# Will this change to a Trainium2 kernel pass its check?

The kernel runs 3 model parts in a row (falcon, hunyuan, whisper) on the 8 cores of one Trainium2 chip. It is written with Tile and Bass and kept as a source tree under src/, which a build step joins into one file. The check builds it, runs it in the instruction-level simulator with the race detector on, and compares the outputs with a reference. The source before the change passes.

## The change

~~~diff
--- a/src/common/layout.py
+++ b/src/common/layout.py
@@ -32,7 +32,7 @@
     wmod01=R2, bm01r=R2 + 11264, wqkv=R2 + 16896, bqkvr=R2 + 28512, cond=R2 + 29568, hrows=R2 + 29920,
     bqkv=R2 - 1056, sq=R2 - 1568, ss=R2 - 1184, hT=R2, zn=R2 + 30048, wmod2=R3, z=R3 + 5632,
     w_o=R1, w_cq=R0, w_co=R2, qT=R4, kT=R4 + 3072, V=R4 + 6144, pt=R4 + 8288, mix=R4 + 22112,
-    memx=R3 + 9856, wckv=R5 + 8192,
+    memx=R0 + 8128, wckv=R5 + 8192,
     wmod345=R0, p=R4, cpt=R4 + 4096, mix2=R4 + 7168, mix2T=R4 + 9984, q2=R4 + 12096, x2b=R4 + 13632, csq=R4 + 15744,
     qc=R5, cT=R5 + 3072, x2rows=R5 + 5184, rall=R5 + 8000, x2tok=R5 + 11072, cAll=R3,
     w_up=R1, part=R1 + 16896, w_down=R0, gate=R0 + 16896, hid=R0 + 22528,
@@ -44,7 +44,6 @@
     condT=(5,), modps=(6, 7, 3), b01ps=(5,), bqkvps=(6,), turnh=(4,), turnv=(6,),
     tp=(4, 5, 6, 7),
     se=(0, 1, 2, 0, 1, 5), s=(0, 1), st=(2, 4), row=(7,), pv=(6,),
-    ttp=(0, 1), kv=(4, 5), tkn=(6,),
     xot=(1, 2), mxt=(3,), acc=(0, 1, 2),
     cacc=(0, 1), cs=(3, 4, 7, 3, 0, 1, 4, 7), css=(2,), ctp=(5,), cpv=(6,), m2t=(2,), coacc=(0, 1, 7),
     mean=(3,), var=(4,), gps=(5, 6, 5), bps=(7,), xps=(6, 7),
@@ -81,7 +80,7 @@
     _apart("hunyuan's first weights beside falcon's down phase", down + FALCON_KEPT + first)
     x = [(FALCON["outbuf"], FALCON["outbuf"] + 24 * KB)]
     x.append((FALCON["outbuf"] + 24 * KB, FALCON["outbuf"] + 32 * KB))
-    norm = _of(HUNYUAN, hT=16896, zn=4096, z=4224, wmod2=5632, w_o=30976, memx=4096, wckv=5632, qT=8288)
+    norm = _of(HUNYUAN, hT=16896, zn=4096, z=4224, wmod2=5632, w_o=30976, wckv=5632, qT=8288)
     first = [span for span in first if span[1] <= R2 + 29920]
     first = [span for span in first if span[0] >= R2 + 16896 or span[1] <= R2]
     _apart("hunyuan's x beside its first stages", x + norm + first + EARLY + HUNYUAN_KEPT)
--- a/src/falcon/down.py
+++ b/src/falcon/down.py
@@ -48,7 +48,7 @@
     def plan(rank):
         return [Move.of(ALL_ENGINES if i == 1 else NEAR_ENGINES, part[:], [(rank ^ i, k.recv[s][:, i - 1, :])])]
     lag = 3.0 if s < NS - 1 else 16.0
-    c = k.send(name + ".send", lambda: k.exchange.deliver(plan, "all", [k.recv[s][:, i - 1, :]]), [b], 8, lag)
+    k.sent[s, i] = c = k.send(name + ".send", lambda: k.exchange.deliver(plan, "all", [k.recv[s][:, i - 1, :]]), [b], 8, lag)
     add = lambda: nc.vector.tensor_tensor(rest[:], rest[:], k.recv[s][:, i - 1, :], ALU.add)
     return op(name + ".add", {"dve": (dve_us(DC), add)}, [c, *waits], 50 + s)
 def plan_down(k, s):
@@ -57,7 +57,7 @@
     add = lambda: nc.vector.tensor_tensor(rest[:], k.x2[s][:], k.b_down[:], ALU.add)
     k.down_base[s] = got = k.ops(tag)(f"{tag}.base", {"dve": (0.6, add)}, [k.hid_ready[s][0]], 50 + s)
     for i, bank in ((1, "acc"), (2, "s0"), (3, "acc")):
-        k.down_added[s] = got = _plan_for_peer(k, s, i, bank, rest, [got])
+        got = _plan_for_peer(k, s, i, bank, rest, [got])
     return _plan_own(k, s, "s1", rest, [got])
 def make_outbuf(k):
     k.outbuf = [Rows(k.at("outbuf", [P, 8, DC], BF, f"outbuf{s}", plus=8 * s * KB)) for s in range(NS)]
--- a/src/falcon/plan.py
+++ b/src/falcon/plan.py
@@ -51,7 +51,7 @@
     tiles = receive()
     k.exchange.open(Block([*k.recv, *k.outbuf, *tiles], 3 * NS + NS + 1 + len(tiles)))
     loaded = k.load("guest", *plan_first(), [k.up_read[3][3]], prio=70)
-    k.here, k.stored, k.down_base, k.down_pe, k.down_added = {}, {}, {}, {}, {}
+    k.here, k.stored, k.down_base, k.down_pe, k.sent = {}, {}, {}, {}, {}
     for s in range(NS):
         plan_gather(k, s, plan_down(k, s))
         if s < NS - 1:
--- a/src/hunyuan/ahead.py
+++ b/src/hunyuan/ahead.py
@@ -3,9 +3,11 @@
 from src.hunyuan.attention import alloc_attention, max_of, scores_of
 from src.hunyuan.config import D, E, KT, NT, SL
 from src.common.weights import rows_along, rows_apart
-from src.hunyuan.cross import plan_text
+from src.hunyuan.cross import (
+    alloc_text, plan_text, text_bias, text_gain, text_gained, text_kv, text_turn, text_turned,
+)
 from src.hunyuan.mod import matvec_steps, mod_finish, plan_wmod, silu_steps
-from src.hunyuan.oproj import square
+from src.hunyuan.oproj import load_own_rows, square
 from src.hunyuan.qkv import (
     alloc_heads, alloc_norm, alloc_stats, ln_apply, qk_out, qk_turn, qkv_bias, qkv_matmul, rms_apply, rms_scale,
     stats_steps, turn_steps,
@@ -53,8 +55,31 @@
             done = op(f"{tag}.{n}.out", {engine: (us_out, out)}, [first], 4, closes=[first], scope="h_" + tag)
             turned[t0 // 2].append(done)
     projected = plan_qkv(k, f, op, turned, bias)
-    return plan_loads(k, f, turned[NT // 2 - 1], projected)
-def plan_loads(k, f, turned, projected):
+    settled = f.settle("settle_parts", "all", f.sent[3, 3], 8.0, 8.5)
+    last, text = plan_loads(k, f, turned[NT // 2 - 1], projected, settled)
+    plan_text_kv(k, op, text, settled)
+    return last
+def plan_text_kv(k, op, loaded, settled):
+    at = lambda name, engine, us, emit, deps, prio, **kw: op(
+        f"h_text.{name}", {engine: (us, emit)}, deps, prio, scope="h_text", **kw)
+    memory = at("alloc", "dve", 0.1, lambda: alloc_text(k), [settled], 4)
+    turned, normed = [], []
+    for g in range(2):
+        tp = Later(lambda: k.bank("tp", [128, 4, 256], BF, name="ttp"))
+        a = at(f"turn{g}", "pe", 0.55, lambda g=g, tp=tp: text_turn(k, g, tp.open()), [loaded, memory], 59, opens="tp")
+        turned.append(at(f"turned{g}", "dve", 0.65, lambda g=g, tp=tp: text_turned(k, g, tp), [a], 5, closes=[a]))
+    for i in range(2):
+        kv, cell = Later(lambda: k.bank("tp", [128, 2, SL], F32, name="kv")), {}
+        def scale(i=i, cell=cell):
+            cell["ss"] = rms_scale(k, k.kz[i][:])
+        a = at(f"kv{i}", "pe", 1.45, lambda i=i, kv=kv: text_kv(k, i, kv.open()), turned, 59, opens="tp")
+        b = at(f"bias{i}", "dve", 0.6, lambda i=i, kv=kv: text_bias(k, i, kv), [a], 5, closes=[a])
+        c = at(f"rms{i}", "act", 0.9, scale, [b], 5)
+        normed.append(at(f"norm{i}", "dve", 0.3, lambda i=i, cell=cell: rms_apply(k, k.kz[i][:], cell["ss"], k.kn[i][:]), [c], 5))
+    tq = Later(lambda: k.bank("tp", [128, 2, 2, 128], BF, name="tkn"))
+    a = at("gain", "pe", 0.3, lambda: text_gain(k, tq.open()), normed, 59, opens="tp")
+    at("gained", "act", 0.75, lambda: text_gained(k, tq), [a], 5, closes=[a])
+def plan_loads(k, f, turned, projected, settled):
     def w_o():
         k.wo = square(k, "w_o", lambda src: rows_along(src, KT))
         k.stream.section("w_o", [k.wo.loads()])
@@ -69,13 +94,14 @@
         k.stream.section("w_co", [k.wco.loads()])
     def text():
         k.stream.section("text", [plan_text(k)])
-    last = f.stored[2][1]
+    last, ops = f.stored[2][1], {}
     for name, size, emit, free in (
-        ("small", 0.6, small, [f.down_pe[3, 2]]), ("w_o", 4.0, w_o, []), ("text", 1.2, text, [f.down_added[3]]),
+        ("small", 0.6, small, [f.down_pe[3, 2]]), ("text", 1.2, text, []), ("w_o", 4.0, w_o, []),
+        ("own_rows", 0.3, lambda: load_own_rows(k, k.nc.sync), [settled]),
         ("w_cq", 4.0, w_cq, [*turned, f.down_pe[3, 0]]), ("w_co", 4.0, w_co, [projected]),
     ):
-        last = f.load("h_" + name, size, emit, [last, *free], prio=61)
-    return last
+        last = ops[name] = f.load("h_" + name, size, emit, [last, *free], prio=61)
+    return last, ops["text"]
 def plan_qkv(k, f, op, turned, bias):
     def alloc():
         alloc_norm(k)
--- a/src/hunyuan/cross.py
+++ b/src/hunyuan/cross.py
@@ -7,7 +7,7 @@
 from src.common.tensor import accumulate, chain, turn
 from src.common.weights import rows_along
 from src.hunyuan.config import D, D_TXT, E, H, HALF, KT, M_TXT, OWN, SL
-from src.hunyuan.qkv import by_head, rms_apply, rms_scale
+from src.hunyuan.qkv import by_head
 def plan_text(k):
     k.memx = k.at("memx", [128, 2, D_TXT], BF)
     k.wckv = k.at("wckv", [128, 2, 8, SL], BF)
@@ -15,35 +15,28 @@
         Load(k.memx, [(k.memx[:], k.ins["mem"].rearrange("(t p) n -> p t n", p=128))]),
         Load(k.wckv, [(k.wckv[:, i, :, :], rows_along(k.ins[n], 8)) for i, n in enumerate(("w_ck", "w_cv"))]),
     ]
+def text_turn(k, g, tp):
+    mem = lambda kk: [k.memx[:, i, 4 * g + kk::8] for i in range(2)]
+    turn_chunks(k.nc, tp, range(4), mem, k.ident)
+def text_turned(k, g, tp):
+    copy(k.nc, DVE, k.memT[:, 4 * g:4 * g + 4, :], tp[:])
+def text_kv(k, i, kv):
+    chain(k.nc, kv[:], [(k.memT[:, kt, block(i)], k.wckv[:, :, kt, :]) for kt in range(8)])
+def text_bias(k, i, kv):
+    nc = k.nc
+    nc.vector.tensor_tensor(k.kz[i][:], by_head(kv[:, 0, :]), by_head(k.bckv[:, 0:SL]), ALU.add)
+    nc.vector.tensor_tensor(k.vc[:, i, :, 0:E], by_head(kv[:, 1, :]), by_head(k.bckv[:, SL:2 * SL]), ALU.add)
+def text_gain(k, tq):
+    turn(k.nc, [(tq[0:E, h, i, :], k.kn[i][:, h, :]) for i in range(2) for h in range(2)], k.ident)
+def text_gained(k, tq):
+    scale(k.nc, ACT, k.kc[0:E, :, :].rearrange("p h (i k) -> p h i k", i=2), tq[0:E, :, :, :], k.gk[0:E, 1:2])
+def alloc_text(k):
+    k.memT = k.keep("memT", [128, 8, M_TXT], BF, "early")
+    k.kz, k.kn = ([k.keep(f"{name}{i}", [128, 2, E], dtype, "early") for i in range(2)] for name, dtype in (("kz", F32), ("kn", BF)))
+    k.kc = k.keep("kc", [128, 2, M_TXT], BF, "early")
+    k.vc = k.keep("vc", [128, 2, 2, E + 1], BF, "early")
+    k.nc.vector.memset(k.vc[:, :, :, E:E + 1], 1.0)
 @scoped
-def text_turn(k):
-    nc = k.nc
-    k.memT = k.keep("memT", [128, 8, M_TXT], BF, "early")
-    for g in range(2):
-        tp = k.bank("ttp", [128, 4, 256], BF)
-        mem = lambda kk: [k.memx[:, i, 4 * g + kk::8] for i in range(2)]
-        turn_chunks(nc, tp, range(4), mem, k.ident)
-        copy(nc, DVE, k.memT[:, 4 * g:4 * g + 4, :], tp[:])
-@scoped
-def text_kv(k, i):
-    nc = k.nc
-    kv = k.bank("kv", [128, 2, SL], F32)
-    chain(nc, kv[:], [(k.memT[:, kt, block(i)], k.wckv[:, :, kt, :]) for kt in range(8)])
-    z = k.z.next()
-    kv = kv[:].rearrange("p a (h e) -> p (a h) e", e=E)
-    nc.vector.tensor_tensor(z[:], kv, by_head(k.bckv[:]), ALU.add)
-    nc.gpsimd.tensor_copy(k.vc[:, i, :, 0:E], z[:, 2:4, :])
-    k.kz[i] = z
-@scoped
-def text_norm(k, i):
-    k.kn[i], z = k.keep(f"kn{i}", [128, 2, E], BF, "early"), k.kz[i][:, 0:2, :]
-    rms_apply(k, z, rms_scale(k, z), k.kn[i][:])
-@scoped
-def text_gain(k):
-    nc = k.nc
-    tq = k.bank("tkn", [128, 2, 2, 128], BF)
-    turn(nc, [(tq[0:E, h, i, :], k.kn[i][:, h, :]) for i in range(2) for h in range(2)], k.ident)
-    scale(nc, ACT, k.kc[0:E, :, :].rearrange("p h (i k) -> p h i k", i=2), tq[0:E, :, :, :], k.gk[0:E, 1:2])
 def text_share(k):
     k.exchange.broadcast(k.Kall[0:E], k.kc[0:E], repeat="R p h k -> S p R h k")
     k.exchange.broadcast(k.Vall[:], k.vc[:], repeat="R p t h e -> S p R t h e")
--- a/src/hunyuan/plan.py
+++ b/src/hunyuan/plan.py
@@ -7,13 +7,12 @@
 from src.hunyuan.config import D, E, H, HALF, HID, HT, KT, M_TXT, NT, OWN, SL
 from src.hunyuan.context import warm_pe
 from src.hunyuan.cross import (
-    alloc_cross, co_part, cq_group, cq_norm, cross_scores, cross_turn, cross_values, text_gain, text_kv,
-    text_norm, text_share, text_turn, turn_mix2,
+    alloc_cross, co_part, cq_group, cq_norm, cross_scores, cross_turn, cross_values, text_share, turn_mix2,
 )
 from src.hunyuan.ffn import alloc_ffn, prepare_up, up_first, up_second
 from src.hunyuan.mod import mod_finish, mod_matvec, plan_wmod
 from src.hunyuan.norm2 import centre, deviation, gate_rows, own_gate, residual_rows, split_gate
-from src.hunyuan.oproj import load_own_rows, o_group, residual_base, square, turn_mix
+from src.hunyuan.oproj import o_group, residual_base, turn_mix
 from src.hunyuan.qkv import plan_wqkv
 from src.hunyuan.vectors import plan_early_vectors, turn_vectors
 def plan_first(k):
@@ -31,17 +30,13 @@
     k.mixg = [k.keep(f"mixg{hf}", [HALF, 8, SL], BF, "early") for hf in range(2)]
     k.m2, k.m345 = (k.keep(f"mall{n}", [128, 8, n]) for n in (11, 33))
     k.exchange.open(Block([k.m2, k.Kall, k.Vall, *k.mixg], 5))
-    k.kn, k.kz = {}, {}
-    load_own_rows(k, nc.sync)
     k.cols = [block(j) for j in range(33)]
     part2 = k.keep("part2", [128, 11])
-    k.kc = k.keep("kc", [128, 2, M_TXT], BF, "early")
-    k.vc = k.keep("vc", [128, 2, 2, E + 1], BF, "early")
-    nc.vector.memset(k.vc[:, :, :, E:E + 1], 1.0)
     def second():
         mod_matvec(k, k.wm2, k.cols[0:KT], part2[:])
         k.exchange.broadcast(k.m2[:], part2[:], repeat="R p t -> S p R t")
-    self_attention(k, second, lambda: text_turn(k))
+        text_share(k)
+    self_attention(k, second, lambda: turn_vectors(k))
 def to_x1(k):
     nc = k.nc
     nc.scalar.preload_act_table_set("natural_log_exp_and_others")
@@ -50,18 +45,11 @@
     k.x1b = k.keep("x1b", [128, KT, OWN], BF, "early")
     k.mixT = k.keep("mixT", [128, KT, OWN], BF, "early")
     k.u = k.ring("u", [128, 4, OWN], F32, 2, "early")
-    text_kv(k, 0)
-    text_norm(k, 0)
-    text_kv(k, 1)
-    text_norm(k, 1)
-    turn_vectors(k)
     mod_finish(k, k.m2[:], k.modT[:, 0:KT], k.vecT[:, 0:KT])
     residual_base(k)
     turn_mix(k, 0)
     warm_pe(k, 3, 7)
     turn_mix(k, 1)
-    text_gain(k)
-    text_share(k)
     for g in range(0, KT, 4):
         o_group(k, g)
 def to_x2(k):
~~~

## Review

The diff moves memx from R3 + 9856 to R0 + 8128 and drops memx from the _apart list in src/common/layout.py. Which tensors share the bytes at R0 + 8128 in the layout tables, what are their sizes, and which groups of tensors does the file check for overlap?

~~~text
$ cat -n src/common/layout.py | sed -n '1,80p'
1	KB = 1024
2	END = 207 * KB + 512
3	SHARED = (209920, END)
4	FALCON = dict(
5	    w_up0=0, w_up1=16 * KB,
6	    x_late=0,
7	    h_in=16 * KB,
8	    w_o=32 * KB,
9	    mix_in=48 * KB,
10	    outbuf=32 * KB,
11	    own=76 * KB,
12	    h2=64 * KB,
13	    x2=80 * KB,
14	    mix_src=88 * KB,
15	    x=92 * KB, xn=100 * KB, h=108 * KB, w_qkv=124 * KB, v=148 * KB, ka=153 * KB, qa=161 * KB, pt=169 * KB,
16	    mix=181 * KB, junk=182 * KB,
17	    w_up2=92 * KB, w_up3=108 * KB, w_down1=124 * KB, w_down2=140 * KB, recv=156 * KB, part=168 * KB,
18	    rest=181 * KB,
19	)
20	FALCON_KEPT = [(189 * KB, SHARED[0])]
21	FALCON_BANKS = dict(acc=(0, 1), s0=(2,), s1=(3,), st=(4,), pv=(6, 7))
22	R4 = 0
23	R0 = R4 + 24640
24	R5 = R0 + 32768
25	E1 = R5 + 13824
26	R2 = E1 + 21440
27	R1 = R2 + 34144
28	R3 = R1 + 30976
29	E2 = R3 + 16896
30	E3 = E2 + 23904
31	HUNYUAN = dict(
32	    wmod01=R2, bm01r=R2 + 11264, wqkv=R2 + 16896, bqkvr=R2 + 28512, cond=R2 + 29568, hrows=R2 + 29920,
33	    bqkv=R2 - 1056, sq=R2 - 1568, ss=R2 - 1184, hT=R2, zn=R2 + 30048, wmod2=R3, z=R3 + 5632,
34	    w_o=R1, w_cq=R0, w_co=R2, qT=R4, kT=R4 + 3072, V=R4 + 6144, pt=R4 + 8288, mix=R4 + 22112,
35	    memx=R3 + 9856, wckv=R5 + 8192,
36	    wmod345=R0, p=R4, cpt=R4 + 4096, mix2=R4 + 7168, mix2T=R4 + 9984, q2=R4 + 12096, x2b=R4 + 13632, csq=R4 + 15744,
37	    qc=R5, cT=R5 + 3072, x2rows=R5 + 5184, rall=R5 + 8000, x2tok=R5 + 11072, cAll=R3,
38	    w_up=R1, part=R1 + 16896, w_down=R0, gate=R0 + 16896, hid=R0 + 22528,
39	    t4=R4, o=R4 + 5632, xb=R4 + 7168, u3=R4 + 17856, recv=R2, outg=R2 + 16896,
40	)
41	EARLY = [(E1, R2 - 1568), (E2, E3)]
42	HUNYUAN_KEPT = [(E3, SHARED[0])]
43	HUNYUAN_BANKS = dict(
44	    condT=(5,), modps=(6, 7, 3), b01ps=(5,), bqkvps=(6,), turnh=(4,), turnv=(6,),
45	    tp=(4, 5, 6, 7),
46	    se=(0, 1, 2, 0, 1, 5), s=(0, 1), st=(2, 4), row=(7,), pv=(6,),
47	    ttp=(0, 1), kv=(4, 5), tkn=(6,),
48	    xot=(1, 2), mxt=(3,), acc=(0, 1, 2),
49	    cacc=(0, 1), cs=(3, 4, 7, 3, 0, 1, 4, 7), css=(2,), ctp=(5,), cpv=(6,), m2t=(2,), coacc=(0, 1, 7),
50	    mean=(3,), var=(4,), gps=(5, 6, 5), bps=(7,), xps=(6, 7),
51	    up=(0, 1, 2, 3, 4, 5), dn=(0, 1, 2, 3, 4, 0, 1, 2, 3, 4, 0, 1, 2, 3, 4, 0, 1, 0),
52	)
53	WHISPER = dict(memT=R1, w_up=R0, w_down=R2, w_coO=R0 + 22528, w_coC=R0 + 25088)
54	WHISPER_EARLY = [(E1, R2), (E2, E3), (R4 + 9280, R4 + 17856)]
55	WHISPER_BESIDE = [(R3, E2), (R1 + 15360, R1 + 16896), (R5, R5 + 11072), (R4 + 17856, R0), (R0 + 31744, R5),
56	                  (R1 + 25344, R3), (R0 + 16896, R0 + 22528)]
57	WHISPER_BEHIND = [(R1 + 16896, R1 + 25344), (R0 + 26368, R0 + 31744), (R0 + 12800, R0 + 16896), (R4, R4 + 9280),
58	                  (R2 + 12800, R2 + 16896), (R2 + 19712, R1)]
59	WHISPER_KEPT = WHISPER_BESIDE + WHISPER_BEHIND
60	WHISPER_BANKS = dict(
61	    lnA=(5,), hT=(7, 5), b_qkv=(2,), xres=(3,), qk=(6,), v=(7,),
62	    qkT=(5,), qkcT=(7,), s=(6, 5, 7), sPT=(6,), smix=(5,),
63	    memT=(0, 1), kv=(2, 3, 4), kv_late=(6, 7),
64	    x=(5, 6), gram=(7,),
65	    cqrows=(0,), cqgb=(5,), cq=(7,), cqT=(7,), cqcT=(5,),
66	    cs=(0, 3), PT=(0, 3, 1, 4), norm=(0,), co=(2,), coc=(5,),
67	    upgb=(4,), x2t=(7,), up=(0, 1, 2, 3, 4), dn=(7, 5, 0), ln3=(6,), red=(4,),
68	)
69	def _apart(what, spans):
70	    spans = sorted(spans)
71	    for (_, end), (start, _) in zip(spans, spans[1:]):
72	        assert end <= start, (what, end, start)
73	def _of(places, **sizes):
74	    return [(places[key], places[key] + size) for key, size in sizes.items()]
75	def check():
76	    for kept in (FALCON_KEPT, HUNYUAN_KEPT + EARLY, WHISPER_KEPT + WHISPER_EARLY):
77	        _apart("spans of a layer", kept + [SHARED])
78	    down = _of(FALCON, w_up0=32 * KB, outbuf=32 * KB, h2=12 * KB, own=3 * KB, x2=8 * KB, w_down1=32 * KB,
79	               recv=24 * KB, rest=8 * KB)
80	    first = _of(HUNYUAN, wmod01=11264, bm01r=5632, wqkv=11616, bqkvr=1056, cond=352, hrows=192, bqkv=1056, sq=384, ss=128)
~~~

layout.py shows memx moves to 24640 + 8128 = 32768, exactly FALCON outbuf (32 KB), so its 4096 bytes lie inside outbuf0, which line 81's context in the diff names as hunyuan's x; wckv at 65600 lies inside the 12 KB that line 78 counts for h2, 65536 to 77824. In src/hunyuan/ahead.py, which reads of outbuf0 stand before the text load, and which waits order it?

~~~text
$ cat -n src/hunyuan/ahead.py | sed -n '14,93p'
14	def receive(k):
15	    k.start()
16	    k.m01 = k.keep("mall22", [128, 8, 22])
17	    return [k.m01]
18	def plan_ahead(k, f, loaded):
19	    op, send = f.plan.op, f.plan.send
20	    f.plan.add_banks("tp", len(k.memory.banks["tp"]))
21	    alloc_stats(k)
22	    def run(name, steps, deps, prio):
23	        for n, (engine, us, emit) in enumerate(steps):
24	            deps = [op(f"{name}.{n}", {engine: (us, emit)}, deps, prio, scope="h_" + name)]
25	        return deps[0]
26	    def at_once(name, steps, deps, prio):
27	        emit = lambda: [emit() for _, _, emit in steps]
28	        first = op(name, {steps[0][0]: (steps[0][1], emit)}, deps, prio, scope="h_" + name)
29	        return op(name + ".rest", {name: (sum(us + SEM_US for _, us, _ in steps[1:]), lambda: None)}, [first])
30	    part01, k.mod01 = k.keep("part01", [128, 22]), k.keep("mod01", [128, 22])
31	    silu = at_once("silu", silu_steps(k), [loaded], 50.3)
32	    matvec = matvec_steps(k, k.wm01, [slice(t, D, KT) for t in range(KT)], part01[:])
33	    share = at_once("matvec", matvec, [silu], 50.3)
34	    gather = lambda: k.exchange.broadcast(k.m01[:], part01[:], "all", repeat="R p t -> S p R t")
35	    sent = send("send_mod", gather, [share], 6, 5.0)
36	    vectors = at_once("vectors", early_vector_steps(k), [share], 50.4)
37	    heads = at_once("heads", head_vector_steps(k), [vectors], 50.4)
38	    bias = at_once("bias", bias_steps(k), [heads], 50.4)
39	    finish = lambda: mod_finish(k, k.m01[:], k.mod01[:], k.b01[:])
40	    mod = run("mod", [("dve", 0.7, finish)], [sent, vectors], 50.5)
41	    applied = []
42	    for tt in range(NT):
43	        stats = run(f"stats{tt}", stats_steps(k, tt), [f.here[tt // 2]], 51.0 + tt // 2)
44	        apply = lambda tt=tt: ln_apply(k, tt)
45	        applied.append(run(f"apply{tt}", [("dve", 0.6, apply)], [stats, *f.stored[tt // 2]], 51.1 + tt // 2))
46	    turned = {}
47	    for t0 in range(0, NT, 2):
48	        steps, deps, tag = turn_steps(k, t0, t0 + 1), [mod, *applied[t0:t0 + 2]], f"turn{t0}"
49	        turned[t0 // 2] = []
50	        for n in range(0, len(steps), 2):
51	            (pe, us, emit), (engine, us_out, out) = steps[n:n + 2]
52	            first = op(f"{tag}.{n}", {pe: (us, emit)}, deps, 52.5 + 0.1 * t0, opens="tp", scope="h_" + tag)
53	            done = op(f"{tag}.{n}.out", {engine: (us_out, out)}, [first], 4, closes=[first], scope="h_" + tag)
54	            turned[t0 // 2].append(done)
55	    projected = plan_qkv(k, f, op, turned, bias)
56	    return plan_loads(k, f, turned[NT // 2 - 1], projected)
57	def plan_loads(k, f, turned, projected):
58	    def w_o():
59	        k.wo = square(k, "w_o", lambda src: rows_along(src, KT))
60	        k.stream.section("w_o", [k.wo.loads()])
61	    def w_cq():
62	        k.wcq = square(k, "w_cq", rows_apart)
63	        k.stream.section("w_cq", [k.wcq.loads()])
64	    def small():
65	        k.wm2, plan_m2 = plan_wmod(k, "wmod2", 22 * 128, 11 * 128)
66	        k.stream.section("first", [plan_m2, plan_late_vectors(k)])
67	    def w_co():
68	        k.wco = square(k, "w_co", rows_apart)
69	        k.stream.section("w_co", [k.wco.loads()])
70	    def text():
71	        k.stream.section("text", [plan_text(k)])
72	    last = f.stored[2][1]
73	    for name, size, emit, free in (
74	        ("small", 0.6, small, [f.down_pe[3, 2]]), ("w_o", 4.0, w_o, []), ("text", 1.2, text, [f.down_added[3]]),
75	        ("w_cq", 4.0, w_cq, [*turned, f.down_pe[3, 0]]), ("w_co", 4.0, w_co, [projected]),
76	    ):
77	        last = f.load("h_" + name, size, emit, [last, *free], prio=61)
78	    return last
79	def plan_qkv(k, f, op, turned, bias):
80	    def alloc():
81	        alloc_norm(k)
82	        alloc_heads(k)
83	        alloc_attention(k)
84	    ready = op("alloc", {"dve": (1.4, alloc)}, [f.down_pe[3, 3]], 4, scope="h_alloc")
85	    out = {}
86	    for tt in range(NT):
87	        tag, where = f"qkv{tt}", ("s0", "s1")[tt % 2]
88	        at = lambda what, engine, us, emit, deps, prio, tag=tag, **kw: op(
89	            f"h_{tag}.{what}", {engine: (us, emit)}, deps, prio, scope="h_" + tag, **kw)
90	        qk, vv = Later(lambda: f.acc("acc", (128, 2, SL), name="qk")), Later(lambda w=where: f.acc(w, (128, SL), name="vv"))
91	        tq, cell = Later(lambda: k.bank("tp", [128, 4, 128], BF, name="tq")), {}
92	        def matmul(tt=tt, qk=qk, vv=vv):
93	            qkv_matmul(k, tt, qk.open(), vv.open())
~~~

The diff gates text only on small, so on f.stored[2][1] and f.down_pe[3, 2], and gives w_cq, placed over memx from R0, no dependency on the text turns; lines 43 to 54 read x through stats, apply and turn steps. Where are at, keep, settle, load, send and op defined, and where are outbuf and down_pe used?

~~~text
$ grep -rnE 'def (at|keep|settle|load|send|op|run|section|release|place|bank|acc|stored|rms_scale|ln_apply|turn_steps|load_own_rows|rms_apply|turn_vectors|square|deliver|broadcast|open|close|retire)\b|outbuf\b|k\.h2\b|\bdown_pe\b|\.hid\b|f\.x\b' src
src/hunyuan/plan.py:24:def take_rows(k, outbuf, stored):
src/hunyuan/plan.py:25:    k.x = [outbuf[t // 2].view(D, 4 * (t % 2), 4) for t in range(NT)]
src/hunyuan/vectors.py:66:def turn_vectors(k):
src/hunyuan/ffn.py:8:    k.hid = k.at("hid", [128, HT, NT, 128], BF)
src/hunyuan/ffn.py:33:    dst = k.hid[:, ht, 3 * hf:3 * hf + 3, :].rearrange("p i (r j) -> p r i j", r=8)
src/hunyuan/ffn.py:61:        k.wdn.moving(nc, d, lambda ht: k.hid[:, ht, tt, :], cols)
src/hunyuan/ffn.py:86:    def settle(self):
src/hunyuan/ahead.py:22:    def run(name, steps, deps, prio):
src/hunyuan/ahead.py:74:        ("small", 0.6, small, [f.down_pe[3, 2]]), ("w_o", 4.0, w_o, []), ("text", 1.2, text, [f.down_added[3]]),
src/hunyuan/ahead.py:75:        ("w_cq", 4.0, w_cq, [*turned, f.down_pe[3, 0]]), ("w_co", 4.0, w_co, [projected]),
src/hunyuan/ahead.py:84:    ready = op("alloc", {"dve": (1.4, alloc)}, [f.down_pe[3, 3]], 4, scope="h_alloc")
src/hunyuan/qkv.py:20:def ln_apply(k, tt):
src/hunyuan/qkv.py:22:def turn_steps(k, *tts):
src/hunyuan/qkv.py:60:def rms_scale(k, z):
src/hunyuan/qkv.py:69:def rms_apply(k, z, ss, zn):
src/hunyuan/oproj.py:9:def square(k, name, order):
src/hunyuan/oproj.py:12:def load_own_rows(k, queue):
src/whisper/mlp.py:30:    k.hid = k.keep("hid", [128, NM, T], BF)
src/whisper/mlp.py:55:        gelu(nc, k.hid[:, m, :], pre[:, m, :], k.upGB[:, m, 1:2])
src/whisper/mlp.py:87:        row, hid = k.w_down.row(m), k.hid[:, m, :]
src/whisper/mlp.py:95:    k.drain.run("down", [k.hid, k.w_down.chunks[0][0]], last)
src/schedule.py:11:def run(program):
src/schedule.py:15:        hunyuan.take_rows(h, f.outbuf, f.out)
src/common/evacuate.py:31:    def run(self, name, reads, parts):
src/common/arena.py:15:    def bank(self, name, shape, dtype, bank):
src/common/arena.py:50:    def at(self, key, shape, dtype, name=None, plus=0):
src/common/arena.py:52:    def keep(self, name, shape, dtype, frame=None):
src/common/arena.py:62:    def bank(self, key, shape, dtype, at=None, name=None):
src/common/stream.py:18:    def section(self, name, plan):
src/common/vectors.py:15:    def load(self):
src/common/layout.py:10:    outbuf=32 * KB,
src/common/layout.py:78:    down = _of(FALCON, w_up0=32 * KB, outbuf=32 * KB, h2=12 * KB, own=3 * KB, x2=8 * KB, w_down1=32 * KB,
src/common/layout.py:82:    x = [(FALCON["outbuf"], FALCON["outbuf"] + 24 * KB)]
src/common/layout.py:83:    x.append((FALCON["outbuf"] + 24 * KB, FALCON["outbuf"] + 32 * KB))
src/common/weights.py:12:        def place(t0, m):
src/common/weights.py:24:    def load(self, i, queue=None, cols=None):
src/common/exchange.py:32:    def open(self, block):
src/common/exchange.py:38:    def close(self):
src/common/exchange.py:52:    def broadcast(self, out, src, group=None, alone=False, **pattern):
src/common/exchange.py:59:    def send(self, slot, plan, group=None, then=None, engines=()):
(84 lines in all)
~~~

The grep put at, keep and bank in src/common/arena.py, lines 15 to 62, and showed in src/hunyuan/plan.py line 25 that hunyuan's k.x are views of falcon's outbuf; the definitions behind f.settle, f.load and f.plan.op did not appear among its 40 lines. What does at do when the bytes it places still belong to another tile, and how does keep choose its place?

~~~text
$ cat -n src/common/arena.py | sed -n '1,80p'
1	from src.common.base import bytes_of
2	from src.common.layout import END
3	BANK = 2048
4	class Arena:
5	    def __init__(self, tc, stack):
6	        self.sbuf = stack.enter_context(tc.sbuf_pool(name="arena", bufs=1))
7	        self.psum = stack.enter_context(tc.psum_pool(name="banks", bufs=1))
8	        self.serial = 0
9	    def _name(self, name):
10	        self.serial += 1
11	        return f"{name}_{self.serial}"
12	    def tile(self, name, shape, dtype, offset):
13	        assert offset + bytes_of(shape, dtype) <= END, (name, shape, offset)
14	        return self.sbuf.tile(list(shape), dtype, name=self._name(name), offset=offset)
15	    def bank(self, name, shape, dtype, bank):
16	        return self.psum.tile(list(shape), dtype, name=self._name(name), offset=BANK * bank)
17	class Frame:
18	    def __init__(self, arena, spans):
19	        self.arena, self.spans = arena, [list(span) for span in spans]
20	    def take(self, size):
21	        for span in self.spans:
22	            if span[0] + size <= span[1]:
23	                span[0] += size
24	                return span[0] - size
25	        raise MemoryError(f"{size} bytes, left: {self.spans}")
26	    def tile(self, name, shape, dtype):
27	        return self.arena.tile(name, shape, dtype, self.take(bytes_of(shape, dtype)))
28	class Ring:
29	    def __init__(self, arena, name, shape, dtype, offset=0, n=1, banks=None):
30	        self.arena, self.name, self.shape, self.dtype = arena, name, shape, dtype
31	        self.offset, self.banks, self.turn = offset, banks, 0
32	        self.n = n if banks is None else len(banks)
33	    def next(self):
34	        k, self.turn = self.turn % self.n, self.turn + 1
35	        if self.banks is not None:
36	            return self.arena.bank(self.name, self.shape, self.dtype, self.banks[k])
37	        return self.arena.tile(self.name, self.shape, self.dtype, self.offset + k * bytes_of(self.shape, self.dtype))
38	class Turns:
39	    def __init__(self, tiles):
40	        self.tiles, self.turn = tiles, 0
41	    def next(self):
42	        self.turn += 1
43	        return self.tiles[(self.turn - 1) % len(self.tiles)]
44	class Memory:
45	    def __init__(self, arena, places, kept, banks, **frames):
46	        self.arena, self.places, self.banks = arena, places, banks
47	        self.kept = Frame(arena, kept)
48	        self.frames = {name: Frame(arena, spans) for name, spans in frames.items()}
49	        self.taken = dict.fromkeys(banks, 0)
50	    def at(self, key, shape, dtype, name=None, plus=0):
51	        return self.arena.tile(name or key, shape, dtype, self.places[key] + plus)
52	    def keep(self, name, shape, dtype, frame=None):
53	        return self.frame(frame).tile(name, shape, dtype)
54	    def frame(self, name):
55	        return self.kept if name is None else self.frames[name]
56	    def ring(self, key, shape, dtype, n=1, frame=None):
57	        if key in self.banks:
58	            return Ring(self.arena, key, shape, dtype, banks=self.banks[key])
59	        if key in self.places:
60	            return Ring(self.arena, key, shape, dtype, self.places[key], n)
61	        return Ring(self.arena, key, shape, dtype, self.frame(frame).take(n * bytes_of(shape, dtype)), n)
62	    def bank(self, key, shape, dtype, at=None, name=None):
63	        if at is None:
64	            banks = self.banks[key]
65	            at = banks[self.taken[key] % len(banks)]
66	            self.taken[key] += 1
67	        return self.arena.bank(name or key, shape, dtype, at)
~~~

arena.py places each at tile at a fixed offset and each keep tile by first fit, with an assertion only against END, so nothing in arena.py itself orders a new tile after the old bytes. The diff moves the text load from down_added[3] and adds k.sent in src/falcon/down.py. Which tiles do s = 3's matmuls, adds and outbuf writes use, and what do down_pe and sent stand for?

~~~text
$ cat -n src/falcon/down.py | sed -n '1,80p'
1	from concourse import bass
2	from src.common.base import ALU, BF, F32, P
3	from src.common.evacuate import ACT
4	from src.common.exchange import Move
5	from src.common.handover import Rows
6	from src.common.layout import KB
7	from src.common.planner import Later, act_us, dve_us, mm_us
8	from src.common.topology import ALL_ENGINES, FAR_ENGINES, NEAR_ENGINES, xor_index
9	from src.common.weights import Weight, rows_apart
10	from src.falcon.config import DC, KF, NS
11	def plan_load_w_down(k, i, deps, prio, pace=None):
12	    def cols_of_peer(t, n):
13	        cols = bass.ds(xor_index(k.core.on(k.nc.sync) % 4, i) * DC, DC)
14	        return rows_apart(k.ins["w_down"][t * P : (t + n) * P, cols])
15	    key = ("w_up1", "w_down1", "w_down2", "w_up0")[i]
16	    k.w_down[i] = w = Weight(k, key, cols_of_peer, KF, DC, 4, whole=True, name=f"w_down{i}")
17	    plain = lambda part: lambda: k.stream.plain(w.load(part))
18	    k.ready_down[i] = [k.load(f"w_down{i}.{part}", 0.5, plain(part), deps, prio=prio, pace=pace) for part in range(4)]
19	def _matmuls(k, s, i, acc, f0=0, count=KF):
20	    hid = lambda f: k.hid[s][:, f, :]
21	    return k.w_down[i].moving(k.nc, acc.opened()[:], hid, ts=range(f0, f0 + count))
22	def _plan_own(k, s, bank, rest, waits):
23	    nc, tag = k.nc, f"down{s}"
24	    acc = Later(lambda: k.acc(bank, (P, DC), name="down"))
25	    def step(f0):
26	        pe = lambda: _matmuls(k, s, 0, acc, f0, 4)
27	        return f"{tag}.0.{f0}", mm_us(DC, 4), pe, [k.hid_ready[s][f0 // 4], k.ready_down[0][f0 // 4]]
28	    first, k.down_pe[s, 0] = k.plan.accumulate(bank, [step(f0) for f0 in range(0, KF, 4)], 50 + s, scope=tag)
29	    op, done, last = k.ops(tag), k.own[s], k.down_pe[s, 0]
30	    if s < NS - 1:
31	        final = lambda: nc.vector.tensor_tensor(done[:], acc[:], rest[:], ALU.add)
32	        return op(f"{tag}.final", {"dve": (0.1 + dve_us(DC), final)}, [last, *waits], 5, closes=[first])
33	    add = lambda: nc.vector.tensor_tensor(rest[:], acc[:], rest[:], ALU.add)
34	    added = op(f"{tag}.own", {"dve": (0.1 + dve_us(DC), add)}, [last, k.down_base[s]], 5, closes=[first])
35	    final = lambda: nc.vector.tensor_copy(done[:], rest[:])
36	    return op(f"{tag}.final", {"dve": (dve_us(DC), final)}, [added, *waits], 60)
37	def _plan_for_peer(k, s, i, bank, rest, waits):
38	    nc, tag = k.nc, f"down{s}"
39	    op, name = k.ops(tag), f"{tag}.{i}"
40	    acc = Later(lambda: k.acc(bank, (P, DC), name="down"))
41	    part = k.at("part", [P, DC], BF, f"part{s}_{i}", plus=(3 * s + i - 1) * DC * 2)
42	    def section():
43	        in_ = acc.open()[:]
44	        reads = [k.hid[s][:], k.w_down[i].chunks[0][0][:]]
45	        k.drain.run(f"down{s}_{i}", reads, [(lambda: _matmuls(k, s, i, acc), acc[:], ACT, part[:], part[:], in_)])
46	    k.down_pe[s, i] = a = op(name, {"pe": (mm_us(DC, KF), section)}, [*k.hid_ready[s], *k.ready_down[i]], 50 + s, opens=bank)
47	    b = op(name + ".copy", {"act": (act_us(DC), lambda: None)}, [a], 9, closes=[a])
48	    def plan(rank):
49	        return [Move.of(ALL_ENGINES if i == 1 else NEAR_ENGINES, part[:], [(rank ^ i, k.recv[s][:, i - 1, :])])]
50	    lag = 3.0 if s < NS - 1 else 16.0
51	    c = k.send(name + ".send", lambda: k.exchange.deliver(plan, "all", [k.recv[s][:, i - 1, :]]), [b], 8, lag)
52	    add = lambda: nc.vector.tensor_tensor(rest[:], rest[:], k.recv[s][:, i - 1, :], ALU.add)
53	    return op(name + ".add", {"dve": (dve_us(DC), add)}, [c, *waits], 50 + s)
54	def plan_down(k, s):
55	    nc, tag = k.nc, f"down{s}"
56	    rest = k.at("rest", [P, DC], F32, f"rest{s}", plus=s * 2 * KB)
57	    add = lambda: nc.vector.tensor_tensor(rest[:], k.x2[s][:], k.b_down[:], ALU.add)
58	    k.down_base[s] = got = k.ops(tag)(f"{tag}.base", {"dve": (0.6, add)}, [k.hid_ready[s][0]], 50 + s)
59	    for i, bank in ((1, "acc"), (2, "s0"), (3, "acc")):
60	        k.down_added[s] = got = _plan_for_peer(k, s, i, bank, rest, [got])
61	    return _plan_own(k, s, "s1", rest, [got])
62	def make_outbuf(k):
63	    k.outbuf = [Rows(k.at("outbuf", [P, 8, DC], BF, f"outbuf{s}", plus=8 * s * KB)) for s in range(NS)]
64	    k.own = [k.at("own", [P, DC], BF, f"own{s}", plus=s * KB) for s in range(NS - 1)] + [k.outbuf[NS - 1][:, 0, :]]
65	    k.nc.vector.memset(k.outbuf[NS - 1][:], 0.0)
66	def plan_gather(k, s, ready):
67	    lanes = lambda rank, _: ALL_ENGINES if rank < 4 else FAR_ENGINES
68	    def gather():
69	        if s < NS - 1:
70	            k.outbuf[s].share(k.exchange, k.own[s][:], "all")
71	        else:
72	            k.outbuf[s].to_rank0(k.exchange, k.own[s][:], lanes, group="all")
73	    k.here[s] = k.send(f"gather{s}", gather, [ready], 5, (10.0, 11.0, 8.0, 6.0)[s])
74	def plan_store(k, s, after=()):
75	    def store(g):
76	        row = (2 * s + g) * P
77	        return lambda: k.outbuf[s].store(k.nc.sync, k.out[row : row + P, :], 4 * g, 4)
78	    deps = [k.here[s], *after]
79	    k.stored[s] = [k.op(f"store{s}.{g}", {"sp": (0.5, store(g))}, deps, 60, lag=2.5, scope=f"store{s}") for g in range(2)]
~~~

Line 54 of src/falcon/plan.py in the diff replaces down_added by sent, and ahead.py calls f.settle, f.load and f.plan.op. What do the lines of src/falcon/plan.py show of settle and of exchange.open?

~~~text
$ cat -n src/falcon/plan.py | sed -n '1,80p'
1	from src.common.base import BF, P
2	from src.common.exchange import Block
3	from src.common.layout import KB
4	from src.common.norms import RowStats
5	from src.falcon.attention import plan_attention, plan_exchange_mix
6	from src.falcon.config import DC, KD, NB, NS
7	from src.falcon.constants import plan_constants, plan_zero_scores
8	from src.falcon.down import make_outbuf, plan_down, plan_gather, plan_load_w_down, plan_store
9	from src.falcon.ln1 import plan_ln1_qkv
10	from src.falcon.oproj import plan_ln2, plan_loads_o, plan_o_proj
11	from src.falcon.up import plan_load_w_up, plan_up
12	def up_to_gelu(k):
13	    k.w_up, k.ready_up, k.w_down, k.ready_down = {}, {}, {}, {}
14	    k.hid, k.hid_ready, k.up_read = {}, {}, {}
15	    k.h_mid = k.at("h", [P, 8, KD // 4 * P], BF, "h_mid", plus=8 * KB)
16	    k.h_in = k.at("h_in", [P, 8, KD // 2 * P], BF)
17	    k.mix_in = [k.at("mix_in", [P, 8, 2, P], BF, f"mix_in{s}", plus=s * 4 * KB) for s in range(NS)]
18	    k.h2 = [k.at("h2", [P, 4, 4, P], BF, f"h2_{s}", plus=s * 4 * KB) for s in range(NS)]
19	    k.st2 = [k.keep(f"st2_{s}", [P, 4, 6]) for s in range(NS)]
20	    k.stats2 = [RowStats(k.st2[s][:], k.keep(f"ln2_sums{s}", [P, 3])) for s in range(NS)]
21	    k.exchange.open(Block([k.h_mid, k.h_in, *k.mix_in, *k.h2, *k.st2], 18))
22	    plan_constants(k)
23	    plan_zero_scores(k)
24	    plan_ln1_qkv(k)
25	    plan_loads_o(k)
26	    k.junk = [(k.at("junk", [P, 512], BF, f"junk{n}", plus=n * KB), None) for n in range(2)]
27	    mix_src = [k.at("mix_src", [P, 2, 2, P], BF, f"mix_src{s}", plus=s * KB) for s in range(NS)]
28	    mixed = [plan_attention(k, j, mix_src[j // 2]) for j in range(NB)]
29	    sent = [plan_exchange_mix(k, s, mix_src[s], mixed[2 * s : 2 * s + 2]) for s in range(NS)]
30	    stats = [plan_o_proj(k, s, sent[s]) for s in range(NS)]
31	    k.h2_in = [plan_ln2(k, s, stats[s]) for s in range(NS)]
32	    qkv = lambda b: [k.k_done[b], k.q_done[b], k.v_done[b], k.v_done[b + 1]]
33	    plan_load_w_up(k, 0, k.x_read, 1.3, pace=k.k_done[4])
34	    plan_load_w_up(k, 2, [*k.x2_ready, k.x_done[1]], 1.4, pace=k.k_done[4])
35	    plan_load_w_up(k, 3, qkv(0) + qkv(2), 1.5, pace=k.k_done[4])
36	    plan_load_w_up(k, 1, qkv(4) + qkv(6), 1.6)
37	    for s in range(NS):
38	        after = [k.last_exp]
39	        if s:
40	            after.append(k.settle(f"settle_h2_{s - 1}", "h2", k.h2_in[s - 1], 8.0, 8.5))
41	        plan_up(k, s, [k.h2_in[s], k.o_done[2]], after)
42	    plan_load_w_down(k, 1, qkv(6), 1.7, pace=k.hid_ready[1][1])
43	    plan_load_w_down(k, 2, mixed, 1.8)
44	    plan_load_w_down(k, 3, k.up_read[3][0:1], 1.9)
45	    plan_load_w_down(k, 0, k.up_read[3][1:2], 2.0)
46	    k.plan.run()
47	def down_and_out(k, receive, plan_first, plan_ahead):
48	    k.exchange.close()
49	    make_outbuf(k)
50	    k.recv = [k.at("recv", [P, 3, DC], BF, f"recv{s}", plus=s * 3 * KB) for s in range(NS)]
51	    tiles = receive()
52	    k.exchange.open(Block([*k.recv, *k.outbuf, *tiles], 3 * NS + NS + 1 + len(tiles)))
53	    loaded = k.load("guest", *plan_first(), [k.up_read[3][3]], prio=70)
54	    k.here, k.stored, k.down_base, k.down_pe, k.down_added = {}, {}, {}, {}, {}
55	    for s in range(NS):
56	        plan_gather(k, s, plan_down(k, s))
57	        if s < NS - 1:
58	            plan_store(k, s)
59	    plan_store(k, NS - 1, [plan_ahead(k, loaded)])
60	    k.plan.run()
~~~

down.py line 64 keeps s = 3 in outbuf3, the adds of line 52 use rest and recv, part is the source of the sends, and sent[3, 3] is the send op of peer 3; plan.py line 40 shows settle used with group h2 and line 52 opens the block with 3 NS + NS + 1 + len(tiles) slots. Where is settle defined, and what claims the early frame in src?

~~~text
$ grep -rnE 'def (settle|send|ops|deliver|add_banks|_settle|accumulate|store|share|view|emit|opened|moving|chunks)\(|class (Plan|Planner|Later|Exchange|Block|Rows)|"early"|\.settle\(|k\.memx|def alloc_' src
src/hunyuan/cross.py:12:    k.memx = k.at("memx", [128, 2, D_TXT], BF)
src/hunyuan/cross.py:15:        Load(k.memx, [(k.memx[:], k.ins["mem"].rearrange("(t p) n -> p t n", p=128))]),
src/hunyuan/cross.py:21:    k.memT = k.keep("memT", [128, 8, M_TXT], BF, "early")
src/hunyuan/cross.py:24:        mem = lambda kk: [k.memx[:, i, 4 * g + kk::8] for i in range(2)]
src/hunyuan/cross.py:39:    k.kn[i], z = k.keep(f"kn{i}", [128, 2, E], BF, "early"), k.kz[i][:, 0:2, :]
src/hunyuan/cross.py:50:def alloc_cross(k):
src/hunyuan/plan.py:29:    k.Kall = k.keep("Kall", [128, 8, 2, M_TXT], BF, "early")
src/hunyuan/plan.py:30:    k.Vall = k.keep("Vall", [128, 8, 2, 2, E + 1], BF, "early")
src/hunyuan/plan.py:31:    k.mixg = [k.keep(f"mixg{hf}", [HALF, 8, SL], BF, "early") for hf in range(2)]
src/hunyuan/plan.py:38:    k.kc = k.keep("kc", [128, 2, M_TXT], BF, "early")
src/hunyuan/plan.py:39:    k.vc = k.keep("vc", [128, 2, 2, E + 1], BF, "early")
src/hunyuan/plan.py:49:    k.x1T = k.keep("x1T", [128, KT, OWN], F32, "early")
src/hunyuan/plan.py:50:    k.x1b = k.keep("x1b", [128, KT, OWN], BF, "early")
src/hunyuan/plan.py:51:    k.mixT = k.keep("mixT", [128, KT, OWN], BF, "early")
src/hunyuan/plan.py:52:    k.u = k.ring("u", [128, 4, OWN], F32, 2, "early")
src/hunyuan/attention.py:8:def alloc_attention(k):
src/hunyuan/ffn.py:7:def alloc_ffn(k):
src/hunyuan/ffn.py:86:    def settle(self):
src/hunyuan/ffn.py:87:        self.k.exchange.settle("down")
src/hunyuan/ffn.py:88:    def store(self, *tts):
src/hunyuan/qkv.py:71:def alloc_heads(k):
src/hunyuan/qkv.py:80:def alloc_stats(k):
src/hunyuan/qkv.py:83:def alloc_norm(k):
src/hunyuan/oproj.py:14:    k.xown = k.keep("xown", [OWN, D], BF, "early")
src/whisper/plan.py:116:    down.settle()
src/whisper/plan.py:122:    bg.settle()
src/whisper/plan.py:127:    bg.settle()
src/whisper/plan.py:134:        bg.settle()
src/whisper/plan.py:166:    k.exchange.settle("local")
src/whisper/loads.py:9:    ins, early = k.ins, "early"
src/whisper/context.py:14:        tile = self.keep(name, shape, dtype, "early")
src/common/handover.py:3:class Rows:
src/common/handover.py:8:    def share(self, exchange, src, group=None):
src/common/handover.py:12:    def view(self, width, first=0, count=NC, tokens=slice(None)):
src/common/handover.py:14:    def store(self, queue, out, first=0, count=NC, cut=slice(None)):
src/common/tensor.py:5:def accumulate(nc, slots):
src/common/weights.py:40:    def moving(self, nc, out, act, cols=slice(None), ts=None, last=None):
src/common/exchange.py:6:class Block(NamedTuple):
src/common/exchange.py:24:class Exchange:
src/common/exchange.py:41:                self.settle(name)
(60 lines in all)
~~~

The grep pointed to src/common/exchange.py lines 6 to 41 for Block, Exchange and settle, and its 40 lines showed Kall, Vall, mixg, xown, kc and vc in hunyuan's early frame. Alloc_text now takes its tiles from that frame, whose first span starts at E1 = 71232 and covers the places of falcon's own and x2. What does settle wait for, for which slots, and may a group be settled before later sends of the same block?

~~~text
$ cat -n src/common/exchange.py | sed -n '1,80p'
1	from concourse import bass
2	from contextlib import ExitStack
3	from typing import NamedTuple, Sequence
4	from src.common.base import CHIP, NC
5	from src.common.topology import address_of, arms, mask_of, reaching
6	class Block(NamedTuple):
7	    tiles: list
8	    slots: int
9	class Move(NamedTuple):
10	    lanes: Sequence
11	    pieces: list
12	    @staticmethod
13	    def of(lanes, src, to):
14	        return Move(lanes, [(src, to)])
15	def arrivals(plan, rank):
16	    moves = [move for sender in range(NC) for move in plan(sender)]
17	    return sum(len(m.lanes) for m in moves if any(to == rank for _, dsts in m.pieces for to, _ in dsts))
18	class Group:
19	    def __init__(self, slot):
20	        self.slot, self.due, self.sources = slot, dict.fromkeys(range(NC), 0), {r: [] for r in range(NC)}
21	    def sent(self, rank, count, aps):
22	        self.due[rank] += count
23	        self.sources[rank] += aps
24	class Exchange:
25	    def __init__(self, tc, stack):
26	        self.tc, self.nc = tc, tc.nc
27	        self.cc = self.block = None
28	        stack.push(self._leave)
29	    def _leave(self, failed, *_):
30	        if failed is None:
31	            self.close()
32	    def open(self, block):
33	        self.close()
34	        self.block = ExitStack()
35	        opened = self.tc.collective(replica_groups=CHIP, sems=block.slots, shared_outs=[t[:] for t in block.tiles])
36	        self.cc = self.block.enter_context(opened)
37	        self.slots, self.groups = list(self.cc.sems), {}
38	    def close(self):
39	        if self.block is not None:
40	            for name in self.groups:
41	                self.settle(name)
42	            self.block.close()
43	        self.block = None
44	    def slot(self):
45	        return self.slots.pop(0)
46	    def _group(self, name):
47	        if name is None:
48	            return None, {}
49	        if name not in self.groups:
50	            self.groups[name] = Group(self.slot())
51	        return self.groups[name], dict(local_sem=self.groups[name].slot)
52	    def broadcast(self, out, src, group=None, alone=False, **pattern):
53	        slot = self.slot()
54	        group, local = self._group(group)
55	        count = self.cc.remote_dma_broadcast_einops(out, src, remote_sem=slot, **pattern, **local)
56	        for rank in range(NC) if group else ():
57	            group.sent(rank, self.nc.gpsimd.remote_dma_broadcast_local_sem_inc, [src])
58	        self.cc.wait_inc(slot, count, acquire=[out], block_collective=alone)
59	    def send(self, slot, plan, group=None, then=None, engines=()):
60	        group, local = self._group(group)
61	        seen = set()
62	        for arm, rank in arms(self.tc, *engines):
63	            taken, moves, sources = 0, [], []
64	            for lanes, pieces in plan(rank):
65	                mask = mask_of(lanes)
66	                assert not mask & taken, (rank, lanes)
67	                taken |= mask
68	                aimed = []
69	                for src, dsts in pieces:
70	                    to = [(dst, address_of(arm, core, lanes)) for core, dst in dsts]
71	                    aimed.append(([src], [bass.Dst(dst, rid=pa.rid, pnc=pa.pnc, write_sem=slot.sem) for dst, pa in to]))
72	                    sources.append(src)
73	                if len(aimed) == 1:
74	                    moves.append(bass.RemoteDMATransfer(dma_engine_mask=mask, srcs=aimed[0][0], dsts=aimed[0][1]))
75	                else:
76	                    how = dict(pieces=aimed, alu_op=bass.HOSTGEN_ALU_COPY)
77	                    moves.append(bass.RemoteDMATransfer(dma_engine_mask=mask, **how))
78	            if moves:
79	                self.cc.remote_dma_fused(moves, **local)
80	            if rank not in seen and group:
~~~

exchange.py lines 46 to 51 take one slot per group name on first use, lines 56 to 57 add a broadcast's count to its group, and send, from line 59 on, fetches a group too; gather3 in down.py line 72 names group all. Does the settle on the following lines clear or drop the group, and what does a later send of group all then meet, given the 18-slot term of falcon's block?

~~~text
$ cat -n src/common/exchange.py | sed -n '80,130p'
80	            if rank not in seen and group:
81	                group.sent(rank, bin(taken).count("1"), sources)
82	            seen.add(rank)
83	            if then:
84	                then(rank)
85	    def deliver(self, plan, group, aps):
86	        slot, due = self.slot(), [arrivals(plan, rank) for rank in range(NC)]
87	        assert len(set(due)) == 1, due
88	        self.send(slot, plan, group)
89	        self.arrived(slot, due[0], aps)
90	    def pair(self, moves, group):
91	        by_parity = [moves(0), moves(1)]
92	        share = 16 // len(by_parity[0])
93	        def plan(rank):
94	            return [
95	                Move(range(n * share, (n + 1) * share), [(src, [(rank ^ flip, dst)]) for dst, src in pieces])
96	                for n, (flip, pieces) in enumerate(by_parity[rank % 2])
97	            ]
98	        self.deliver(plan, group, [dst for parity in by_parity for _, pieces in parity for dst, _ in pieces])
99	    def to_rank0(self, place, src, lanes=reaching, group=None, own=False, then=None, engines=()):
100	        slot = self.slot()
101	        senders = range(0 if own else 1, NC)
102	        def plan(rank):
103	            return [Move.of(lanes(rank, 0), src, [(0, place(rank))])] if rank in senders else []
104	        def arrived(rank):
105	            if rank == 0:
106	                self.arrived(slot, arrivals(plan, 0), [place(r) for r in senders])
107	                if then:
108	                    then()
109	        self.send(slot, plan, group, arrived, engines)
110	    def arrived(self, slot, count, aps):
111	        self.cc.wait_inc(slot, count, acquire=aps)
112	    def settle(self, name):
113	        group = self.groups[name]
114	        due, group.due = group.due, dict.fromkeys(range(NC), 0)
115	        if not any(due.values()):
116	            return
117	        sources, group.sources = group.sources, {r: [] for r in range(NC)}
118	        if len(set(due.values())) == 1:
119	            every = []
120	            for ap in (ap for r in range(NC) for ap in sources[r]):
121	                if not any(ap is one for one in every):
122	                    every.append(ap)
123	            self._settled(group, due[0], every)
124	            return
125	        for _, rank in arms(self.tc):
126	            if due[rank]:
127	                self._settled(group, due[rank], sources[rank])
128	    def _settled(self, group, count, aps):
129	        self.cc.wait_inc(group.slot, count, acquire_for_writing=aps, block_collective=True)
~~~

exchange.py lines 112 to 129 show settle keeps the group and its slot, zeroes the due counts and waits with block_collective for the sends issued so far, so a later gather3 counts afresh and takes no new group slot. The diff passes turn_vectors instead of text_turn as the last argument of self_attention. Where does self_attention call second and that argument, and which PSUM banks are open there?

~~~text
$ cat -n src/hunyuan/attention.py | sed -n '22,84p'
22	def max_of(k, u, i, part, keys, s):
23	    row_max(k.nc, u["neg"][:, i, part:part + 1], s[:, 0:keys.stop - keys.start], negate=True)
24	def score_max(k, u, i, part, keys, s=None):
25	    s = s or k.sps.next()
26	    scores_of(k, u, i, keys, s)
27	    max_of(k, u, i, part, keys, s)
28	def max_row(k, u):
29	    nc, (hf, h) = k.nc, u["id"]
30	    row = k.bank("row", [128, 384], F32)
31	    neg = k.negb.next()
32	    nc.vector.tensor_tensor(neg[:], u["neg"][:, :, 0], u["neg"][:, :, 1], ALU.min)
33	    for i in range(3):
34	        to_row(nc, row[96:97, block(i)], neg[:, i:i + 1], k.ident)
35	    copy(nc, ACT, k.qT[96:97, h, block(3 * hf, 3)], row[96:97, :])
36	def exp_scores(k, u, pair):
37	    nc, (hf, h) = k.nc, u["id"]
38	    if pair == 0:
39	        u["pt"] = k.pt.next()
40	    st = k.stps.next()
41	    for j in range(2):
42	        chain(nc, st[:, j, 0:384], [(k.kT[:, h, block(2 * pair + j)], k.qT[:, h, block(3 * hf, 3)])])
43	    exp_shifted(nc, u["pt"][:, 2 * pair:2 * pair + 2, :], st[:, :, 0:384])
44	def weigh_values(k, u, i):
45	    nc, (_, h) = k.nc, u["id"]
46	    if i == 0:
47	        u["pv"] = k.bank("pv", [128, 3, E + 1], F32)
48	    chain(nc, u["pv"][:, i, :], [(u["pt"][:, t, block(i)], k.V[:, t, h, :]) for t in range(NT)])
49	    if i == 2:
50	        divide_by_sums(nc, u["mix"][:, :, E * h:E * h + E], u["pv"], k.rec.next()[:])
51	def maxima(k, n, part, *tiles):
52	    cut = 512 if n < 2 else 384
53	    for i in tiles:
54	        score_max(k, k.units[n], i, part, range(cut, T) if part else range(0, cut))
55	@scoped
56	def self_attention(k, second, last):
57	    def E_(n, pair):
58	        exp_scores(k, k.units[n], pair)
59	    def V(n, i):
60	        weigh_values(k, k.units[n], i)
61	    def M(n, part, i):
62	        maxima(k, n, part, i)
63	    def R(n):
64	        max_row(k, k.units[n])
65	    def X(hf):
66	        k.exchange.broadcast(k.mixg[hf][:], k.units[2 * hf]["mix"][:], alone=hf == 1,
67	                             rearrange="R (S j) t f -> S (t j) R f", sizes={"j": 16, "t": 3})
68	    for n in range(2):
69	        for i in range(3):
70	            score_max(k, k.units[n], i, 1, range(512, T), k.bank("se", [128, 512], F32))
71	        if n == 0:
72	            second()
73	            R(0)
74	    jobs = dict(E=E_, R=R, M=M, V=V, X=X, L=last)
75	    in_order("E00 R1 M200 E01 M210 M201 E02 M211 M202 E10 M212 V00 R2 M300 E11 V01 M310 M301 E12 M311 V02", jobs)
76	    in_order("M302 E20 M312 V10 R3 E21 V11 E22 V12 X0 E30 V20 E31 V21 E32 L V22 V30 V31 V32 X1", jobs)
~~~

Line 76 runs L, the last callback, after V21 and before V22; line 47 takes the pv bank, 6 by layout.py line 46, at V20, and line 50 reads it at V22, so unit 2's pv is live at L, where the diff puts turn_vectors. Which bank does turn_vectors take in src/hunyuan/vectors.py, line 66 on, and what does it read and write?

~~~text
$ cat -n src/hunyuan/vectors.py | sed -n '36,84p'
36	    k.bqkv = k.at("bqkv", [128, 3 * SL], BF)
37	    parts = ((0, 0, 2 * SL), (1, 2 * SL, 3 * SL))
38	    def spread():
39	        ps.append(k.bank("bqkvps", [128, 2, 512], F32))
40	        for i, c0, c1 in parts:
41	            spread_row(nc, ps[0][:, i, 0:c1 - c0], k.ones, k.bqkvr[:, c0:c1])
42	    def out():
43	        for i, c0, c1 in parts:
44	            nc.vector.tensor_copy(k.bqkv[:, c0:c1], ps[0][:, i, 0:c1 - c0])
45	    return [("pe", 0.4, spread), ("dve", 0.8, out)]
46	def plan_late_vectors(k):
47	    k.late = Stack(k, "late_rows", [("b_mod", 2 * D), "b_o", "b_co", "b_down", "b_up"])
48	    k.vcol = k.late.at
49	    k.bckv = k.keep("bckv", [128, 2 * SL], BF)
50	    return [k.late.load(), on_all_partitions(k, k.bckv, ("b_ck", "b_cv"), SL)]
51	def head_vector_steps(k):
52	    nc, ps = k.nc, []
53	    k.headT = k.keep("headT", [E, 20])
54	    k.gk = k.keep("gk", [128, 2])
55	    def turn_rows():
56	        ps.append(k.bank("turnh", [128, 32], BF))
57	        turn(nc, [(ps[0][0:E, 0:20], k.hrows[:])], k.ident)
58	    def out():
59	        nc.vector.memset(k.gk[:], 1.0)
60	        nc.vector.tensor_copy(k.headT[:], ps[0][0:E, 0:20])
61	        for i in range(2):
62	            gq, gk = (k.headT[:, j:j + 1] for j in (2 * i, 2 * i + 1))
63	            nc.vector.scalar_tensor_tensor(k.gk[0:E, i:i + 1], gq, SCALE, gk, ALU.mult, ALU.mult)
64	    return [("pe", 0.2, turn_rows), ("dve", 0.4, out)]
65	@scoped
66	def turn_vectors(k):
67	    nc = k.nc
68	    ps = k.bank("turnv", [128, 96], BF)
69	    k.late.turn(k, ps)
70	    k.vecT = k.keep("vecT", [128, 83])
71	    nc.vector.tensor_copy(k.vecT[:], ps[:, 0:83])
72	    nc.vector.tensor_scalar(k.vecT[:, 22:33], k.vecT[:, 22:33], 1.0, None, ALU.add)
~~~

vectors.py line 68 takes turnv, which layout.py line 44 puts in bank 6 alone, so turn_vectors claims pv's bank while unit 2's pv still awaits V22's matmul and the divide. What do the docs say happens when a tile is placed over bytes of an older tile whose later accesses come after it in program order: a wait cycle, a refusal, or a read of another tensor's data?

~~~text
$ grep -rnE '[Dd]eadlock|releas|overlapp|stale|older tile|same (bytes|offset|slot|bank)|use.after|still (live|alive|used)' docs
(library or docs, not printed)
~~~

Docs/trainium-docs/programming-models/02-tile.md line 206 says of a manual_schedule region that, on an engine kept in written order there, the compile stops as a deadlock when an instruction needs a pool slot whose only way of coming free is an instruction further on in that engine's order; line 246 makes a tile's release depend on all accessors. If the kernel is scheduled that way, the turnv bank is likely such a slot. The memx, early-frame and w_cq orders stay open, as the planner was not read. Does the changed kernel's check show this deadlock?

## Verdict

1. The change moves the text projections into falcon's down phase, memx to 32768, and puts turn_vectors in place of text_turn as job L.
2. Before, L ran text_turn with bank ttp, (0, 1) in layout.py line 47, and turn_vectors ran in to_x1, after self_attention.
3. Now attention.py line 76 orders V20, V21, L, V22. V20 takes pv (line 47), V22 writes slice 2 (line 48) and then divides pv (line 50). layout.py gives pv bank 6 (line 46) and turnv bank 6 (line 44). vectors.py line 68 takes turnv at L. Its first write needs pv released; the release depends on all pv accessors, among them V22, which stands later. Both chains are likely PE work in written order, so turnv waits for V22 and V22 stands behind turnv. This likely fires and weighs most.
4. Settle of group all: exchange.py lines 112 to 129 keep the group's slot and zero its counts, with block_collective, so later sends start a new count. This is closed for the count.
5. Open: memx over outbuf0 against x's readers; w_cq, from R0 = 24640, over memx without a dependency on the text turns (ahead.py lines 73 to 77 and the diff); alloc_text over falcon's own and h2 bytes. The planner's order was not read. Were w_cq emitted first, its load would likely only wait for the text turns, which stand on another engine.
6. Outcome: deadlock at build.

Forecast: deadlock.

## The check

~~~text
tile_stack_falcon_hunyuan_whisper.py: 51 modules, 3514 lines
E   concourse.bass_interp.DeadlockException: Deadlock detected!
E   Tile turnv_531_11925 (needed by I-11926, InstMatmult from src/common/tensor.py:12) is waiting for a slot of tag 'offset=12288 bytes=2048 bufs=1 align_bytes=32' of pool 'banks' (bufs=1); all of that tag's slots are held by pv_528_11903.
E   Tile wmod345_586_12439 (needed by I-12447, InstDMACopy from src/common/stream.py:31) is waiting for a slot of tag 'offset=24640 bytes=8448 bufs=1 align_bytes=32' of pool 'arena' (bufs=1); live tiles on the bytes of that tag's free slots: w_cq_451_11553, w_cq_452_11554.
E   If the tiles on a line above must be live at the same time, raise bufs= for their tag or give some of them another tag.
E   If tiles on the same bytes must be live at the same time, give one of them other bytes, for example with offset= or a larger ring window.
Core 0 deadlocked waiting for tile slot turnv_531_11925 (space=PSUM, bytes=262144, tag=Some("offset=12288 bytes=2048 bufs=1 align_bytes=32_banks_98")) in I-11926
Core 0 deadlocked waiting for tile slot wmod345_586_12439 (space=SB, bytes=1081344, tag=Some("offset=24640 bytes=8448 bufs=1 align_bytes=32_arena_95")) in I-12447
(cores stuck: [0]; every core's waits and its program are in check.log)
1 failed
~~~

## Finding the cause

The build stopped with turnv_531_11925 waiting at offset 12288, that is bank 6 at 2048 bytes a bank, for the slot held by pv_528_11903, as the trace said; wmod345 also waits for w_cq. Which functions of src take the banks turnv, s, mxt, xot, acc, se and ttp, so that another bank for turnv can be judged?

~~~text
$ grep -rnE 'bank\("(turnv|turnh|s|se|row|mxt|xot|acc|modps|b01ps|tp|condT)"|ring\("(s|st|acc|mxt|xot|modps|se|row|cs)"|turn_vectors|"turnv"|sps|stps|add_banks|warm_pe' src/hunyuan
src/hunyuan/cross.py:55:    k.csps = k.ring("cs", [OWN, 2, M_TXT], F32)
src/hunyuan/cross.py:89:        s = k.csps.next()
src/hunyuan/plan.py:8:from src.hunyuan.context import warm_pe
src/hunyuan/plan.py:17:from src.hunyuan.vectors import plan_early_vectors, turn_vectors
src/hunyuan/plan.py:39:    self_attention(k, second, lambda: turn_vectors(k))
src/hunyuan/plan.py:51:    warm_pe(k, 3, 7)
src/hunyuan/plan.py:89:    warm_pe(k, 2, 2)
src/hunyuan/plan.py:102:    warm_pe(k, 1, 4)
src/hunyuan/vectors.py:25:        ps.append(k.bank("b01ps", [128, 22], F32))
src/hunyuan/vectors.py:56:        ps.append(k.bank("turnh", [128, 32], BF))
src/hunyuan/vectors.py:66:def turn_vectors(k):
src/hunyuan/vectors.py:68:    ps = k.bank("turnv", [128, 96], BF)
src/hunyuan/mod.py:14:        c.append(k.bank("condT", [128, 2], F32))
src/hunyuan/mod.py:42:        ps.append(k.bank("modps", [128, len(pieces) * n, 2], F32))
src/hunyuan/attention.py:9:    k.sps = k.ring("s", [128, 512], F32)
src/hunyuan/attention.py:10:    k.stps = k.ring("st", [128, 2, 512], F32)
src/hunyuan/attention.py:25:    s = s or k.sps.next()
src/hunyuan/attention.py:30:    row = k.bank("row", [128, 384], F32)
src/hunyuan/attention.py:40:    st = k.stps.next()
src/hunyuan/attention.py:70:            score_max(k, k.units[n], i, 1, range(512, T), k.bank("se", [128, 512], F32))
src/hunyuan/ahead.py:22:    f.plan.add_banks("tp", len(k.memory.banks["tp"]))
src/hunyuan/ahead.py:68:        tp = Later(lambda: k.bank("tp", [128, 4, 256], BF, name="ttp"))
src/hunyuan/ahead.py:72:        kv, cell = Later(lambda: k.bank("tp", [128, 2, SL], F32, name="kv")), {}
src/hunyuan/ahead.py:79:    tq = Later(lambda: k.bank("tp", [128, 2, 2, 128], BF, name="tkn"))
src/hunyuan/ahead.py:117:        tq, cell = Later(lambda: k.bank("tp", [128, 4, 128], BF, name="tq")), {}
src/hunyuan/ahead.py:136:            u, s, tag, keys = n, Later(lambda: k.bank("tp", [128, 512], F32, name="se")), f"max{n}{i}", range(0, 512)
src/hunyuan/context.py:13:def warm_pe(k, n, b):
src/hunyuan/qkv.py:30:            held.append(k.bank("tp", [128, 4, 128 * n], BF))
src/hunyuan/oproj.py:24:        tp = k.bank("xot", [128, 8, OWN], BF)
src/hunyuan/oproj.py:30:    tp = k.bank("mxt", [128, KT, HALF], BF)
src/hunyuan/oproj.py:38:    acc = k.bank("acc", [128, 4, OWN], F32)
~~~

In src/hunyuan only vectors.py line 68 takes turnv, and attention.py lines 9 to 10 give the rings s, one bank each, and st, two banks each, so st at (2, 4) covers 2 to 5; banks 0 and 1 remain beside row 7 and pv 6. What does src/hunyuan/plan.py do after self_attention, and where does wmod345 stand, the second tile the message names?

~~~text
$ cat -n src/hunyuan/plan.py | sed -n '18,72p'
18	def plan_first(k):
19	    k.wm01, plan_m01 = plan_wmod(k, "wmod01", 0, 22 * 128, pieces=2)
20	    vectors = plan_early_vectors(k)
21	    plan = [vectors[0:2], plan_m01[0:1], plan_m01[1:2], plan_m01[2:], vectors[2:], plan_wqkv(k)]
22	    return 3.0, lambda: k.stream.section("hunyuan", plan)
23	def take_rows(k, outbuf, stored):
24	    k.x = [outbuf[t // 2].view(D, 4 * (t % 2), 4) for t in range(NT)]
25	    k.x_stored = stored
26	def to_self_attention(k):
27	    nc = k.nc
28	    k.Kall = k.keep("Kall", [128, 8, 2, M_TXT], BF, "early")
29	    k.Vall = k.keep("Vall", [128, 8, 2, 2, E + 1], BF, "early")
30	    k.mixg = [k.keep(f"mixg{hf}", [HALF, 8, SL], BF, "early") for hf in range(2)]
31	    k.m2, k.m345 = (k.keep(f"mall{n}", [128, 8, n]) for n in (11, 33))
32	    k.exchange.open(Block([k.m2, k.Kall, k.Vall, *k.mixg], 5))
33	    k.cols = [block(j) for j in range(33)]
34	    part2 = k.keep("part2", [128, 11])
35	    def second():
36	        mod_matvec(k, k.wm2, k.cols[0:KT], part2[:])
37	        k.exchange.broadcast(k.m2[:], part2[:], repeat="R p t -> S p R t")
38	        text_share(k)
39	    self_attention(k, second, lambda: turn_vectors(k))
40	def to_x1(k):
41	    nc = k.nc
42	    nc.scalar.preload_act_table_set("natural_log_exp_and_others")
43	    k.xpT = k.keep("xpT", [128, KT, OWN])
44	    k.x1T = k.keep("x1T", [128, KT, OWN], F32, "early")
45	    k.x1b = k.keep("x1b", [128, KT, OWN], BF, "early")
46	    k.mixT = k.keep("mixT", [128, KT, OWN], BF, "early")
47	    k.u = k.ring("u", [128, 4, OWN], F32, 2, "early")
48	    mod_finish(k, k.m2[:], k.modT[:, 0:KT], k.vecT[:, 0:KT])
49	    residual_base(k)
50	    turn_mix(k, 0)
51	    warm_pe(k, 3, 7)
52	    turn_mix(k, 1)
53	    for g in range(0, KT, 4):
54	        o_group(k, g)
55	def to_x2(k):
56	    nc = k.nc
57	    k.rstd = k.keep("rstd", [128, OWN])
58	    k.qc = k.at("qc", [E, H, OWN], BF)
59	    k.cT = k.at("cT", [128, 2, KT, HALF], BF)
60	    k.x2rows = k.at("x2rows", [OWN, D], BF)
61	    k.rall = k.at("rall", [128, 8, OWN], F32)
62	    k.x2tok = k.at("x2tok", [128, NT, SL], BF)
63	    k.cAll = [k.at("cAll", [128, 8, KT, HALF], BF, plus=8448 * hf) for hf in range(2)]
64	    k.exchange.open(Block([k.m345, *k.cAll, k.rall, k.x2tok], 6))
65	    k.x2T = k.xpT
66	    alloc_cross(k)
67	    q2 = [cq_group(k, 0)]
68	    b0 = k.vcol["b_co"]
69	    nc.vector.tensor_tensor(k.x1T[:], k.x1T[:], spread(k.vecT[:, b0:b0 + KT], OWN), ALU.add)
70	    q2.append(cq_group(k, 1))
71	    cq_norm(k, 0, q2[0])
72	    q2.append(cq_group(k, 2))
~~~

plan.py lines 35 to 54 show that vecT is first needed at line 48, after self_attention, and that turn_vectors stays the L job; these lines do not show wmod345. Banks 0 and 1 hold the s ring, whose last maxima, M312, stand near the head of attention.py line 76, before L. Does turnv in bank 0 let the build and the run complete?

The message names turnv_531, waiting for the slot at offset 12288, bank 6, held by pv_528. attention.py line 76 runs L between V21 and V22. V20 took pv for that unit in bank 6 (line 47), and its last matmul and its divide come with V22 (lines 48 to 50). The change made turn_vectors the L job, and vectors.py line 68 takes turnv, which layout.py line 44 also puts in bank 6. turnv's first matmul needs pv released, while pv's last accesses stand behind it. The removed text_turn had used banks 0 and 1 at that point. The line that set it off is the self_attention call in src/hunyuan/plan.py, now line 39. The wait of wmod345 for w_cq is likely a consequence: w_cq's readers stand behind the blocked instruction.

~~~diff
--- a/src/common/layout.py
+++ b/src/common/layout.py
@@ -41,7 +41,7 @@
 EARLY = [(E1, R2 - 1568), (E2, E3)]
 HUNYUAN_KEPT = [(E3, SHARED[0])]
 HUNYUAN_BANKS = dict(
-    condT=(5,), modps=(6, 7, 3), b01ps=(5,), bqkvps=(6,), turnh=(4,), turnv=(6,),
+    condT=(5,), modps=(6, 7, 3), b01ps=(5,), bqkvps=(6,), turnh=(4,), turnv=(0,),
     tp=(4, 5, 6, 7),
     se=(0, 1, 2, 0, 1, 5), s=(0, 1), st=(2, 4), row=(7,), pv=(6,),
     xot=(1, 2), mxt=(3,), acc=(0, 1, 2),
~~~

The build will likely get past turnv, because bank 0 is free of the s ring's maxima at L, and both waits in the message should vanish. The check will likely pass. The main remaining risk is the order of w_cq and the early frame against memx and falcon's tiles, which was left open.

~~~text
tile_stack_falcon_hunyuan_whisper.py: 51 modules, 3514 lines
Relative error of output 0 in the simulator: 4.741e-03
Relative error of output 1 in the simulator: 5.486e-03
Relative error of output 2 in the simulator: 7.072e-03
1 passed
~~~

## Why

In src/hunyuan/attention.py, line 76 runs job L between V21 and V22. V20 has by then taken tile pv in bank 6, and V22 still has to write pv's last slice and divide (lines 47 to 50). The change made turn_vectors job L, and src/common/layout.py line 44 put its tile turnv in bank 6 too. The build stopped as a deadlock: turnv waited for the slot at offset 12288, held by pv. With turnv moved to bank 0 and nothing else altered, the check passed. The second wait, wmod345 for w_cq, did not recur; the runs do not isolate why. To carry away: the build failed when job L took the bank of the unfinished pv, and held with L's tile elsewhere, ttp in banks 0 and 1 before the change, turnv in 0 after the fix.

Read before the verdict: src/common/layout.py:1-80, src/hunyuan/ahead.py:14-93, src/common/arena.py:1-80, src/falcon/down.py:1-80, src/falcon/plan.py:1-80, src/common/exchange.py:1-80, src/common/exchange.py:80-130, src/hunyuan/attention.py:22-84, src/hunyuan/vectors.py:36-84.
